# Will this change to a Trainium2 kernel pass its check?

The kernel runs 3 model parts in a row (nomic, lumina, bloom560) on the 8 cores of one Trainium2 chip. It is written with Tile and Bass and kept as a source tree under src/, which a build step joins into one file. The check builds it, runs it in the instruction-level simulator with the race detector on, and compares the outputs with a reference. The source before the change passes.

## The change

~~~diff
--- a/src/bloom/attention.py
+++ b/src/bloom/attention.py
@@ -7,7 +7,7 @@
 def prepare(core):
     t, v = core.t, core.nc.vector
     core.dve.by(v.memset(t["b_Q"][:, :, :], 0.0))
-    core.dve.by(v.memset(t["b_qk"][:, :], 0.0))
+    core.dve.by(v.memset(t["b_qk"][:, :, :, :], 0.0))
     core.dve.by(v.memset(t["b_one"][:, :], 1.0))
     core.dve.by(v.memset(t["b_ones"][:, :], 1.0))
 def loads(core):
@@ -15,16 +15,16 @@
     key = 4 * np.arange(128)[None, :] + np.arange(4)[:, None]
     table = core.nc.inline_tensor((PAST - key).reshape(1, PAST).astype(np.float32))
     after = core.now()
-    core.stream.load("b_alibi", t["b_alibi"][:, :], table[:, :].to_broadcast([32, PAST]), after)
-    for h in range(2):
-        src = core.ins["bloom560_slope"][h:h + 1].unsqueeze(0).to_broadcast([B, 1])
-        core.stream.load("b_slope", t["b_slope"][B * h:B * (h + 1), 0:1], src, after)
+    core.stream.load("b_alibi", t["b_alibi"][:, :], table[:, :].to_broadcast([128, PAST]), after)
+    core.stream.load("b_slope", t["b_slope"][:, :], core.ins["bloom560_slope"].unsqueeze(0).to_broadcast([128, 2]), after)
 def bias(core):
-    t, v = core.t, core.nc.vector
+    t, v, heads = core.t, core.nc.vector, core.c["spread_f32"]
     core.stream.need(v, "b_alibi", "b_slope")
-    stat = t["b_stat"]
-    core.dve.by(v.tensor_scalar_mul(stat[:, SLOPE:SLOPE + 1], t["b_slope"][:, 0:1], -1.0)).wait(v)
-    core.dve.by(v.tensor_scalar_mul(t["b_alibi"][:, :], t["b_alibi"][:, :], stat[:, SLOPE:SLOPE + 1]))
+    slope = t["b_stat"][:, SLOPE:SLOPE + 1]
+    core.dve.by(v.tensor_mul(slope, t["b_slope"][:, 0:1], heads[:, 0:1])).wait(v)
+    core.dve.by(v.scalar_tensor_tensor(slope, t["b_slope"][:, 1:2], heads[:, 64:65], slope, core.alu.mult, core.alu.add)).wait(v)
+    core.dve.by(v.tensor_scalar_mul(slope, slope, -1.0)).wait(v)
+    core.dve.by(v.tensor_scalar_mul(t["b_alibi"][:, :], t["b_alibi"][:, :], slope))
 def scores(core):
     t, v, pe = core.t, core.nc.vector, core.nc.tensor
     core.dve.mark().wait(v)
@@ -33,15 +33,18 @@
     for h in range(2):
         rows = slice(64 * h, 64 * (h + 1))
         core.dve.by(v.tensor_copy(flat[rows, B * h:B * h + 33 * (B - 1) + 1:33], q[rows, :]))
-        ready = core.dve.by(v.tensor_mul(t["b_qk"][rows, B * h:B * (h + 1)], q[rows, :], k[rows, :]))
+        four = lambda view: view[rows, :].unsqueeze(1).to_broadcast([64, 4, B])
+        ready = core.dve.by(v.tensor_mul(t["b_qk"][rows, :, h, :], four(q), four(k)))
     bank, small = core.side.next(), core.side.next()
-    ps = bank.take(pe)[0:32, :]
+    ps = bank.take(pe)
     ready.wait(pe)
     for m in core.kt_ready:
         m.wait(pe)
-    accumulate(core, ps, [(t["b_Q"][:, b, :], t["b_KT"][:, b, :]) for b in range(B)])
-    new = small.take(pe)[0:32, 0:1]
-    done = core.pe.by(accumulate(core, new, [(t["b_qk"][:, :], t["b_one"][:, :])]))
+    for i in range(4):
+        for c in range(4):
+            accumulate(core, ps[32 * c:32 * (c + 1), :], [(t["b_Q"][:, 4 * c + i, :], t["b_KT"][:, 4 * c + i, :])], start=i == 0, stop=i == 3)
+    new = small.take(pe)[:, 0:1]
+    done = core.pe.by(accumulate(core, new, [(t["b_qk"][:, :, :, :].rearrange("p c h b -> p (c h b)"), t["b_one"][:, :])]))
     yield
     stat, sc = t["b_stat"], t["b_scores"]
     done.wait(v)
@@ -56,12 +59,12 @@
     core.dve.by(v.reciprocal(stat[:, INV:INV + 1], stat[:, SUM:SUM + 1])).wait(v)
     core.dve.by(v.tensor_mul(stat[:, NEW:NEW + 1], t["b_P"][:, PAST:PAST + 1], stat[:, INV:INV + 1])).wait(v)
     for i, col in enumerate((INV, NEW)):
-        core.dve.by(v.tensor_scalar_mul(t["b_diag"][:, i, :], core.c["stack16_f32"][0:32, :], stat[:, col:col + 1]))
+        core.dve.by(v.tensor_scalar_mul(t["b_diag"][:, i, :], core.c["pick_f32"], stat[:, col:col + 1]))
     core.p_ready = done
 def mix(core):
     t, v, pe = core.t, core.nc.vector, core.nc.tensor
     bank = core.side.next()
-    ps = half_words(bank.take(pe))[:, 0:128].rearrange("p (j r) -> p j r", r=32)
+    ps = half_words(bank.take(pe))[:, 0:512].rearrange("p (j r) -> p j r", r=128)
     core.p_ready.wait(pe)
     done = core.pe.by(transposes(core, [(ps[:, j, :], t["b_P"][:, 128 * j:128 * (j + 1)]) for j in range(4)]))
     yield
@@ -73,12 +76,13 @@
     core.stream.need(pe, "b_V")
     turned.wait(pe)
     spread = ps[:, 64:64 + 2 * B]
-    accumulate(core, spread, [(core.c["spread_f32"][0:32, :], t["b_diag"][:, :, :].rearrange("p i b -> p (i b)"))])
+    accumulate(core, spread, [(core.c["spread_f32"], t["b_diag"][:, :, :].rearrange("p i b -> p (i b)"))])
     for part in range(4):
         for b in range(4 * part, 4 * part + 4):
             for h in range(2):
+                row = 32 * (b // 4) + B * h + b
                 accumulate(core, ps[64 * h:64 * (h + 1), b:b + 1],
-                           [(t["b_V"][:, b, h, 64 * j:64 * (j + 1)], t["b_PT"][:, j, B * h + b:B * h + b + 1]) for j in range(4)])
+                           [(t["b_V"][:, b, h, 64 * j:64 * (j + 1)], t["b_PT"][:, j, row:row + 1]) for j in range(4)])
         done = core.pe.by(core.last_matmul)
         yield
     done.wait(v)
--- a/src/bloom/out.py
+++ b/src/bloom/out.py
@@ -1,3 +1,4 @@
+from src.common.glu import two_halves
 from src.common.mm import accumulate
 from src.bloom.config import B, D, FT, KD
 from src.bloom.norm import norm
@@ -32,17 +33,11 @@
     bank.give(mark)
     core.hid_ready = core.on_act(t["b_hid"][:, :, :], t["b_pre"][:, :, :], "Gelu_apprx_tanh", (mark,))
 def parts(core, exchange):
-    t, v, pe = core.t, core.nc.vector, core.nc.tensor
+    t, pe = core.t, core.nc.tensor
     core.stream.need(pe, "b_wd")
     core.hid_ready.wait(pe)
-    for j in range(2):
-        cols = slice(512 * j, 512 * (j + 1))
-        bank = core.side.next()
-        ps = bank.take(pe)[0:B, :]
-        done = core.pe.by(accumulate(core, ps, [(t["b_hid"][:, m, :], t["b_wd"][:, m, cols]) for m in range(FT)]))
-        done.wait(v)
-        mark = core.dve.by(v.tensor_copy(t["b_part"][:, cols], ps))
-        bank.give(mark)
+    mark = two_halves(core, core.side.next(), B, [t["b_hid"][:, m, :] for m in range(FT)],
+                      lambda cols: [t["b_wd"][:, m, cols] for m in range(FT)], t["b_part"])
     return exchange.post("b_parts", lambda r: [(to, t["b_parts"][B * r:B * (r + 1), :], t["b_part"][:, :]) for to in range(8)], [mark])
 def total(core, came):
     t, v, pe = core.t, core.nc.vector, core.nc.tensor
--- a/src/bloom/plan.py
+++ b/src/bloom/plan.py
@@ -10,9 +10,9 @@
     Region(core, P_WORK, P_WORK + 6144, (L_FFN, END)).take("b_wqkv", [128, KD, 384], BF16)
     a = Region(core, P_WORK + 9216, S, (L_FFN, END))
     a.take("b_wu", [128, KD, 128 * FT], BF16)
-    a.take("b_scores", [32, PAST + 4], F32)
-    a.take("b_alibi", [32, PAST], F32)
-    a.take("b_P", [32, PAST + 4], BF16)
+    a.take("b_scores", [128, PAST + 4], F32)
+    a.take("b_alibi", [128, PAST], F32)
+    a.take("b_P", [128, PAST + 4], BF16)
     Region(core, F1, WO, (L_FFN, END)).take("b_wd", [128, FT, D], BF16)
     c = Region(core, F2 + 6144 + 3072 + 6528, P, (L_FFN, END))
     c.take("b_wo", [128, KD, 128], BF16)
@@ -31,12 +31,12 @@
     s.take("b_mom", [128, 3, B], F32)
     s.take("b_qkv", [128, 3, B], F32)
     s.take("b_Q", [128, B, 32], BF16)
-    s.take("b_qk", [128, 32], F32)
+    s.take("b_qk", [128, 4, 2, B], F32)
     s.take("b_one", [128, 1], F32)
-    s.take("b_slope", [32, 1], BF16)
-    s.take("b_stat", [32, 8], F32)
-    s.take("b_diag", [32, 2, B], F32)
-    s.take("b_PT", [128, 4, 32], BF16)
+    s.take("b_slope", [128, 2], BF16)
+    s.take("b_stat", [128, 8], F32)
+    s.take("b_diag", [128, 2, B], F32)
+    s.take("b_PT", [128, 4, 128], BF16)
     s.take("b_mix", [128, B], BF16)
     s.take("b_mid", [128, 2, B], F32)
     s.take("b_y", [128, B], F32)
--- a/src/common/attention.py
+++ b/src/common/attention.py
@@ -82,7 +82,9 @@
         self.units, maxima, self.beside = self._plan(order)
         for f in maxima:
             f()
+            self.core.warm(self.product, self.unit // 256)
     def open(self):
+        self.core.warm(self.product, 4)
         self._rows(*self.units[0])
     def run(self):
         units = len(self.units)
@@ -90,7 +92,8 @@
         later = {}
         for u in range(units):
             for kt in range(n):
-                step = kt + LAG if u == 0 else max(kt + LAG, RESUME + kt // 2)
+                resume = RESUME if self.beside[u] else RESUME + 1
+                step = kt + LAG if u == 0 else max(kt + LAG, resume + kt // 2)
                 later.setdefault(u * n + step, []).append((u, kt))
         for u in range(units):
             self.rows_ready.wait(self.core.nc.tensor)
--- a/src/common/consts.py
+++ b/src/common/consts.py
@@ -16,8 +16,8 @@
     stack = {n: (p[:, None] % n == np.arange(n)[None, :]) * 1.0 for n in (16, 32, 64)}
     narrow = dict(ident=np.eye(128), halves=halves, pairs=pairs, heads=(p[:, None] // E == p[None, :] // E) * 1.0,
                   stack32=stack[32], stack64=stack[64], stack16=stack[16])
-    wide = dict(ident=np.eye(128), stack16=stack[16], mean=np.full((128, 128), 1.0 / 1024),
-                spread=(p[:, None] // 16 == p[None, :] // E) * 1.0)
+    wide = dict(ident=np.eye(128), pick=stack[16] * (p[:, None] // 32 == np.arange(16)[None, :] // 4),
+                mean=np.full((128, 128), 1.0 / 1024), spread=(p[:, None] // 16 % 2 == p[None, :] // E) * 1.0)
     return narrow, wide
 def _load(core, region, name, parts):
     table = core.nc.inline_tensor(np.concatenate(list(parts.values()), axis=1).astype(np.float32))
@@ -29,7 +29,7 @@
     for name, a in parts.items():
         core.c[name + suffix] = tile[:, at:at + a.shape[1]]
         at += a.shape[1]
-def load(core, region, epsilons):
+def load(core, region, epsilons, tables):
     v, (narrow, wide) = core.nc.vector, _matrices()
     core.c = {}
     first = {"ident": wide.pop("ident")}
@@ -39,6 +39,7 @@
     core.stream.need(v, "ident_f32")
     core.c["ident"] = ident[:, :]
     core.ident_ready = core.dve.by(v.tensor_copy(ident[:, :], core.c["ident_f32"]))
+    tables()
     staged = _load(core, Region(core, STAGING, STAGING + 2560, (N_PREP, N_PREP)), "const", narrow)
     tile = region.take("const_bf16", list(staged.shape), BF16)
     _name(core, tile, narrow, "")
--- a/src/common/glu.py
+++ b/src/common/glu.py
@@ -22,6 +22,18 @@
     banks[1].give(mark)
     s.give(mark)
     return mark
+def two_halves(core, bank, rows, lhsT, weights, out):
+    pe, v = core.nc.tensor, core.nc.vector
+    ps = bank.take(pe)
+    halves = [(ps[32 * j:32 * j + rows, :], weights(slice(512 * j, 512 * (j + 1)))) for j in range(2)]
+    for k, a in enumerate(lhsT):
+        for half, w in halves:
+            accumulate(core, half, [(a, w[k])], start=k == 0, stop=k == len(lhsT) - 1)
+    core.pe.by(core.last_matmul).wait(v)
+    for j, (half, _) in enumerate(halves):
+        mark = core.dve.by(v.tensor_copy(out[:, 512 * j:512 * (j + 1)], half))
+    bank.give(mark)
+    return mark
 def copy_out(core, on_act, out, ps, done):
     if on_act:
         return core.on_act(out, ps, "Copy", (done,))
--- a/src/lumina/ffn.py
+++ b/src/lumina/ffn.py
@@ -1,5 +1,5 @@
 from concourse import bass
-from src.common.glu import copy_out, tile
+from src.common.glu import copy_out, tile, two_halves
 from src.common.mm import accumulate
 from src.common.sems import Ring, Slot
 from src.lumina.config import BLOCK, EARLY, FT, KD, NEXT, PAIR
@@ -50,16 +50,12 @@
             units.load(2)
     return mark
 def early(core, exchange, ready):
-    t, pe, v = core.t, core.nc.tensor, core.nc.vector
+    t, pe = core.t, core.nc.tensor
     ready.wait(pe)
     core.stream.need(pe, "l_d0", "l_d1")
-    for j in range(2):
-        cols = slice(512 * j, 512 * (j + 1))
-        bank = core.side.next()
-        ps = bank.take(pe)[0:NEXT, :]
-        pairs = [(t["l_hidb"][:, m, :], core.l_units.view["d", m // 2][:, m % 2, cols]) for m in range(EARLY)]
-        mark = copy_out(core, False, t["l_bpart"][:, cols], ps, core.pe.by(accumulate(core, ps, pairs)))
-        bank.give(mark)
+    units = core.l_units.view
+    mark = two_halves(core, core.side.next(), NEXT, [t["l_hidb"][:, m, :] for m in range(EARLY)],
+                      lambda cols: [units["d", m // 2][:, m % 2, cols] for m in range(EARLY)], t["l_bpart"])
     return exchange.post("l_bparts", lambda r: [(to, t["l_bparts"][NEXT * r:NEXT * (r + 1), :], t["l_bpart"][:, :]) for to in range(8)], [mark])
 PIECES = ((0, 512), (512, 512), (1024, 256), (1280, 256))
 def _down(core, units, which, cols, ps, between):
--- a/src/nomic/inputs.py
+++ b/src/nomic/inputs.py
@@ -19,7 +19,7 @@
     for side, h in enumerate((pid & 1, (pid + 1) & 1)):
         for n, name in enumerate(("nomic_cos", "nomic_sin")):
             tab = core.ins[name]
-            load("tables", t["n_cs"][:, n, 5 * side:5 * side + 4, :], _side(tab[256:, :], h, 4).rearrange("i p c -> p i c"))
+            load("tables", t["n_cs"][:, n, 5 * side:5 * side + 4, :], _side(tab[256:, :], h, 128))
             load("tables", t["n_cs"][:, n, 5 * side + 4, :], _side(tab[0:256, :], h, 1)[0])
 def _projections(core, pid, names):
     w = core.t["n_wqkv"]
--- a/src/nomic/prep.py
+++ b/src/nomic/prep.py
@@ -44,7 +44,8 @@
         at = 4 * BLOCK * (tile // 5)
         out = t["n_tabT"][:, :, at:at + 4 * BLOCK].rearrange("p r (i j) -> p r i j", j=BLOCK)
         if count == 4:
-            pairs = [(out[:, r, :, 0:MAIN], ps.rearrange("p (i r c) -> p r i c", i=4, r=2)[:, r]) for r in range(2)]
+            pairs = [(out[:, r, :, 0:MAIN].rearrange("p i (q j) -> p i q j", j=4),
+                      ps.rearrange("p (j r i q) -> p r i q j", j=4, r=2, i=4)[:, r]) for r in range(2)]
         else:
             pairs = [(out[:, r, :, MAIN:], ps.rearrange("p (r i j) -> p r i j", r=2, i=4)[:, r]) for r in range(2)]
         marks = [_moved(core, n % 2 == 0, o, s, done) for o, s in pairs]
--- a/src/schedule.py
+++ b/src/schedule.py
@@ -35,8 +35,7 @@
 from src.nomic import prep, qkv as n_qkv
 from src.nomic.config import D, MAIN, REST, T, UNIT
 def begin(core, region):
-    consts.load(core, region, (1e-05, 1e-06))
-    n_in.tables(core)
+    consts.load(core, region, (1e-05, 1e-06), lambda: n_in.tables(core))
     n_in.early(core)
     core.params = Params(core, region)
     for name in ("g_a", "b_a", "g_m", "b_m"):
~~~

## Review

The change moves table loads and adds warm calls, and it edits the begin function of schedule.py. In what order do the stages of begin run?

~~~text
$ cat -n src/schedule.py | sed -n '1,80p'
1	from functools import partial
2	from concourse import mybir
3	from src.bloom import attention as b_att
4	from src.bloom import cache as b_cache
5	from src.bloom import out as b_out
6	from src.bloom import plan as b_plan
7	from src.bloom import qkv as b_qkv
8	from src.common import consts
9	from src.common.arena import Region
10	from src.common.core import BF16, F32, Core
11	from src.common.exchange import Exchange
12	from src.common.layout import LOW, W
13	from src.common.params import Params
14	from src.common.rope import Rope
15	from src.common.stages import END, N_PREP
16	from src.lumina import attention as l_att
17	from src.lumina import ffn as l_ffn
18	from src.lumina import finish as l_fin
19	from src.lumina import fold as l_fold
20	from src.lumina import handover as l_hand
21	from src.lumina import inputs as l_in
22	from src.lumina import mod as l_mod
23	from src.lumina import out_proj as l_out
24	from src.lumina import plan as l_plan
25	from src.lumina import prep as l_prep
26	from src.lumina import qkv as l_qkv
27	from src.lumina.config import EARLY, FT, UNIT as L_UNIT
28	from src.lumina.ffn import PIECES
29	from src.nomic import attention as n_att
30	from src.nomic import ffn as n_ffn
31	from src.nomic import finish as n_fin
32	from src.nomic import inputs as n_in
33	from src.nomic import out_proj as n_out
34	from src.nomic import plan as n_plan
35	from src.nomic import prep, qkv as n_qkv
36	from src.nomic.config import D, MAIN, REST, T, UNIT
37	def begin(core, region):
38	    consts.load(core, region, (1e-05, 1e-06))
39	    n_in.tables(core)
40	    n_in.early(core)
41	    core.params = Params(core, region)
42	    for name in ("g_a", "b_a", "g_m", "b_m"):
43	        core.params.vector(f"n_{name}", core.ins[f"nomic_{name}"])
44	    l_in.vectors(core)
45	    b_cache.vectors(core)
46	    n_in.late(core)
47	    l_in.tables(core)
48	    l_in.projections(core)
49	def nomic(core, exchange):
50	    pe, v, act = core.nc.tensor, core.nc.vector, core.nc.scalar
51	    core.zeros_ready = core.dve.by(v.memset(core.t["zeros"][:, :], 0.0))
52	    padded = n_att.surround(core)
53	    core.warm(core.banks.slot[4], 8)
54	    core.ident_ready.wait(pe)
55	    turn = core.banks.ring(6, 7)
56	    prep.turn_x(core, turn, range(5))
57	    ready = prep.tables(core)
58	    prep.turn_x(core, turn, range(5, 10))
59	    prep.turn_tables(core, turn, ready)
60	    core.cast()
61	    core.mark_all(pe, v)
62	    rope = Rope(core, core.t["n_rope_at"], UNIT, "halves", core.banks.ring(0, 1), core.banks.ring(2, 3))
63	    core.stream.need(pe, "w_kA", "w_qA", "w_B")
64	    jobs = [n_qkv.keys_a(core, c) for c in range(4)] + [n_qkv.queries_a(core, c) for c in range(2)] + [n_qkv.single_b(core, c) for c in range(4)]
65	    vring = core.banks.ring(4, 5)
66	    for i, job in enumerate(jobs):
67	        rope.run(job)
68	        if i:
69	            n_qkv.value(core, vring, i - 1)
70	    rope.flush()
71	    n_qkv.value(core, vring, 9)
72	    core.params.turn(core.banks.slot[4])
73	    core.params.ready.wait(act)
74	    scond = l_mod.condition(core)
75	    core.pin_table()
76	    core.dve.mark().wait(pe)
77	    padded.wait(pe)
78	    n_in.ffn(core, core.now())
79	    l_in.modulation(core)
80	    att = n_att.bound(core)
~~~

The change adds warm calls to common/attention.py. Which slots does it use?

~~~text
$ cat -n src/common/attention.py | sed -n '1,80p'
1	from functools import partial
2	from concourse import mybir
3	from src.common.banks import BANK
4	from src.common.core import BF16, F32
5	from src.common.mm import accumulate
6	from src.common.sems import Ring, Slot
7	SCALE = 0.125
8	MAXROWS = slice(64, 66)
9	LAG, RESUME = 2, 5
10	def constants(KT, QT, V):
11	    return [(KT[64:128, :, :], 0.0), (QT[64:128, :, :], 0.0), (V[:, :, :, 64:128], 1.0), (KT[MAXROWS, :, :], -1.0)]
12	class Attention:
13	    def __init__(self, core, region, sums_region, queries, unit, keys, rows_on_dve):
14	        self.core, self.queries, self.unit, self.keys = core, queries, unit, keys
15	        self.tiles, self.per_head = keys // 128, queries // unit
16	        self.width = keys // (2 * -(-keys // (2 * BANK)))
17	        self.parts = keys // (2 * self.width)
18	        self.rows_on_dve = rows_on_dve
19	        qt = queries // 128
20	        self.part = region.take("att_part", [128, qt, 2 * self.parts, 3], F32)
21	        self.top = region.take("att_top", [128, qt, 3], F32)
22	        self.split = region.take("att_split", [128, qt, 2], BF16)
23	        self.scaled = []
24	        self.probs = Ring(Slot(region.take(f"att_p{i}", [128, unit], BF16)) for i in range(7))
25	        self.sums = Slot(sums_region.take("att_sums", [64, unit], F32))
26	    def bind(self, KT, QT, KA, QA, V, dest, wide, narrow, product):
27	        self.KT, self.QT, self.KA, self.QA, self.V, self.dest = KT, QT, KA, QA, V, dest
28	        self.wide, self.narrow, self.product = wide, narrow, product
29	    def _tiles(self, j):
30	        return range(-(-j * self.unit // 128), -(-(j + 1) * self.unit // 128))
31	    def _pair(self, q, p):
32	        at = p * self.width
33	        rows = (slice(0, 64), slice(64, 128))
34	        self._maxima([(self.QA[r, 128 * q:128 * (q + 1)], self.KA[r, at:at + self.width]) for r in rows], self.part[:, q, p, 0:2], "X")
35	    def _single(self, q, p):
36	        keys = [slice((2 * p + b) * self.width, (2 * p + b + 1) * self.width) for b in range(2)]
37	        self._maxima([(self.QT[:, 2, 128 * q:128 * (q + 1)], self.KT[:, 2, k]) for k in keys], self.part[:, q, p, 2:3], "XY")
38	    def _maxima(self, operands, out, axes):
39	        core, v = self.core, self.core.nc.vector
40	        slot = self.wide.next()
41	        pair = slot.take(core.nc.tensor)
42	        for b, (lhsT, rhs) in enumerate(operands):
43	            inst = accumulate(core, pair[:, b, 0:self.width], [(lhsT, rhs)])
44	        core.pe.by(inst).wait(v)
45	        slot.give(core.dve.by(v.tensor_reduce(out, pair[:, :, 0:self.width], getattr(mybir.AxisListType, axes), mybir.AluOpType.max)))
46	    def _rows(self, h, j):
47	        core, v, pe = self.core, self.core.nc.vector, self.core.nc.tensor
48	        first, last = self._tiles(j)[0], self._tiles(j)[-1] + 1
49	        parts = self.parts * (2 if h < 2 else 1)
50	        core.dve.mark().wait(v)
51	        top = self.part[:, first:last, 0, h]
52	        if parts > 1:
53	            top = self.top[:, first:last, h]
54	            view = self.part[:, first:last, 0:parts, h]
55	            core.dve.by(v.tensor_reduce(top, view, mybir.AxisListType.X, mybir.AluOpType.max)).wait(v)
56	        core.dve.by(v.tensor_copy(self.split[:, first:last, 0], top)).wait(v)
57	        ready = core.dve.by(v.tensor_sub(self.split[:, first:last, 1], top, self.split[:, first:last, 0]))
58	        slot = self.wide.next()
59	        pair = slot.take(pe)
60	        ready.wait(pe)
61	        for q in range(first, last):
62	            at = 128 * (q - first)
63	            inst = core.nc.tensor.matmul(pair[0:2, 0, at:at + 128], lhsT=self.split[:, q, :], rhs=core.c["ident"],
64	                                         start=True, stop=True)
65	        done = core.pe.by(inst)
66	        out, in_ = self.QT[MAXROWS, h, 128 * first:128 * last], pair[0:2, 0, 0:128 * (last - first)]
67	        if self.rows_on_dve:
68	            done.wait(v)
69	            mark = core.dve.by(v.tensor_copy(out, in_))
70	        else:
71	            mark = core.on_act(out, in_, "Copy", (done,))
72	        slot.give(mark)
73	        self.rows_ready = mark
74	    def _plan(self, order):
75	        a, b = order
76	        units = [(2, a), (2, b)] + [(h, j) for j in order for h in range(2)]
77	        pairs = {j: [partial(self._pair, q, p) for q in self._tiles(j) for p in range(2 * self.parts)] for j in order}
78	        singles = {j: [partial(self._single, q, p) for q in self._tiles(j) for p in range(self.parts)] for j in order}
79	        third, half = len(pairs[a]) // 4, len(pairs[b]) // 2
80	        return units, singles[a], [singles[b] + pairs[a][:third], pairs[a][third:], pairs[b][:half], pairs[b][half:], [], []]
~~~

The schedule showed core.warm called on a bank slot at line 53. What does core.warm write in the PSUM bank, and what does it wait on?

~~~text
$ cat -n src/common/core.py | sed -n '1,43p'
1	from concourse import mybir
2	from src.common.arena import Arena
3	from src.common.banks import Banks
4	from src.common.sems import Count
5	from src.common.stream import Stream
6	F32, BF16 = mybir.dt.float32, mybir.dt.bfloat16
7	class Core:
8	    def __init__(self, tc, ins):
9	        nc = self.nc = tc.nc
10	        self.tc, self.ins = tc, {name: tensor[:] for name, tensor in ins.items()}
11	        self.pe, self.act, self.dve = Count(tc, "pe"), Count(tc, "act"), Count(tc, "dve")
12	        self.arena = Arena(nc)
13	        self.banks = Banks(nc)
14	        self.pool = Count(tc, "pool")
15	        landed = {}
16	        self.stream, self.front = Stream(tc, nc.sync, "stream", 12, landed), Stream(tc, nc.scalar, "front", 12, landed)
17	        self.t, self.dram, self.counts, self.alu = {}, {}, {}, mybir.AluOpType
18	    def place(self, name, shape, dtype, offset, life):
19	        self.t[name] = self.arena.place(name, shape, dtype, offset, life)
20	        return self.t[name]
21	    def count(self, name):
22	        if name not in self.counts:
23	            self.counts[name] = Count(self.tc, name)
24	        return self.counts[name]
25	    def now(self):
26	        return [c.mark() for c in (self.pe, self.act, self.dve)]
27	    def mark_all(self, *engs):
28	        for m in self.now():
29	            for eng in engs:
30	                m.wait(eng)
31	    def warm(self, bank, n):
32	        ps = bank.take(self.nc.tensor)
33	        self.zeros_ready.wait(self.nc.tensor)
34	        for _ in range(n):
35	            self.nc.tensor.matmul(ps, lhsT=self.t["zeros"][:, 0:128], rhs=self.t["zeros"][:, :], start=True, stop=True)
36	    def pin_table(self):
37	        self.nc.scalar.preload_act_table_set("natural_log_exp_and_others")
38	    def on_pool(self, inst):
39	        return self.pool.by(inst)
40	    def on_act(self, out, in_, func="Copy", after=(), **kw):
41	        for m in after:
42	            m.wait(self.nc.scalar)
43	        return self.act.by(self.nc.scalar.activation(out, in_, getattr(mybir.ActivationFunctionType, func), **kw))
~~~

The attention lines showed give with a mark after take on an engine. How do Slot and Ring in sems.py order takers against the last giver?

~~~text
$ cat -n src/common/sems.py | sed -n '1,36p'
1	class Mark:
2	    def __init__(self, count, n):
3	        self.count, self.n = count, n
4	    def wait(self, eng):
5	        self.count.wait(eng, self.n)
6	class Count:
7	    def __init__(self, tc, name):
8	        self.sem, self.n, self.passed = tc.alloc_semaphore(name), 0, {}
9	    def by(self, inst, step=1):
10	        inst.then_inc(self.sem, step)
11	        self.n += step
12	        return Mark(self, self.n)
13	    def mark(self):
14	        return Mark(self, self.n)
15	    def wait(self, eng, n):
16	        key = str(eng.engine)
17	        if n > self.passed.get(key, 0):
18	            eng.wait_ge(self.sem, n)
19	            self.passed[key] = n
20	class Slot:
21	    def __init__(self, view):
22	        self.view, self.owed = view, []
23	    def take(self, *engs):
24	        for mark in self.owed:
25	            for eng in engs:
26	                mark.wait(eng)
27	        return self.view
28	    def give(self, *marks):
29	        self.owed = list(marks)
30	class Ring:
31	    def __init__(self, slots):
32	        self.slots, self.turn = list(slots), 0
33	    def next(self):
34	        slot = self.slots[self.turn % len(self.slots)]
35	        self.turn += 1
36	        return slot
~~~

The change edits consts.py to load the nomic tables between two constant tables. Where does consts.py load the constants, and where does it wait for them?

~~~text
$ cat -n src/common/consts.py | sed -n '1,50p'
1	import numpy as np
2	from src.common.arena import Region
3	from src.common.core import BF16, F32
4	from src.common.layout import WO
5	from src.common.stages import N_PREP
6	E = 64
7	STAGING = WO + 33664
8	def _matrices():
9	    p = np.arange(128)
10	    halves = np.zeros((128, 128))
11	    pairs = np.zeros((128, 128))
12	    for m in range(128):
13	        e = m % E
14	        halves[m + 32 if e < 32 else m - 32, m] = -1.0 if e < 32 else 1.0
15	        pairs[m ^ 1, m] = -1.0 if e % 2 == 0 else 1.0
16	    stack = {n: (p[:, None] % n == np.arange(n)[None, :]) * 1.0 for n in (16, 32, 64)}
17	    narrow = dict(ident=np.eye(128), halves=halves, pairs=pairs, heads=(p[:, None] // E == p[None, :] // E) * 1.0,
18	                  stack32=stack[32], stack64=stack[64], stack16=stack[16])
19	    wide = dict(ident=np.eye(128), stack16=stack[16], mean=np.full((128, 128), 1.0 / 1024),
20	                spread=(p[:, None] // 16 == p[None, :] // E) * 1.0)
21	    return narrow, wide
22	def _load(core, region, name, parts):
23	    table = core.nc.inline_tensor(np.concatenate(list(parts.values()), axis=1).astype(np.float32))
24	    tile = region.take(name, list(table.shape), F32)
25	    core.front.load(name, tile[:, :], table[:, :])
26	    return tile
27	def _name(core, tile, parts, suffix):
28	    at = 0
29	    for name, a in parts.items():
30	        core.c[name + suffix] = tile[:, at:at + a.shape[1]]
31	        at += a.shape[1]
32	def load(core, region, epsilons):
33	    v, (narrow, wide) = core.nc.vector, _matrices()
34	    core.c = {}
35	    first = {"ident": wide.pop("ident")}
36	    _name(core, _load(core, region, "ident_f32", first), first, "_f32")
37	    narrow.pop("ident")
38	    ident = region.take("ident_bf16", [128, 128], BF16)
39	    core.stream.need(v, "ident_f32")
40	    core.c["ident"] = ident[:, :]
41	    core.ident_ready = core.dve.by(v.tensor_copy(ident[:, :], core.c["ident_f32"]))
42	    staged = _load(core, Region(core, STAGING, STAGING + 2560, (N_PREP, N_PREP)), "const", narrow)
43	    tile = region.take("const_bf16", list(staged.shape), BF16)
44	    _name(core, tile, narrow, "")
45	    _name(core, _load(core, region, "const_f32", wide), wide, "_f32")
46	    core.cast = lambda: (core.stream.need(v, "const"), core.dve.by(v.tensor_copy(tile[:, :], staged[:, :])))
47	    eps = region.take("const_eps", [128, len(epsilons)], F32)
48	    for i, e in enumerate(epsilons):
49	        core.dve.by(v.memset(eps[:, i:i + 1], e))
50	        core.c[f"eps{e}"] = eps[:, i:i + 1]
~~~

Open hazards: warm on the product bank, the order of tables against const. Which banks form product, wide and narrow for nomic?

~~~text
$ cat -n src/nomic/attention.py | sed -n '1,33p'
1	from src.common.attention import Attention, constants
2	from src.common.heads import head_slots
3	from src.nomic.config import BLOCK, OWN, T, UNIT
4	def surround(core):
5	    t, pool = core.t, core.nc.gpsimd
6	    for view, value in [*constants(t["n_KT"], t["n_QT"], t["n_V"]), (t["l_ones"][:, :], 1.0)]:
7	        core.pool.mark().wait(pool)
8	        mark = core.on_pool(pool.memset(view, value))
9	    return mark
10	def bound(core):
11	    t = core.t
12	    att = Attention(core, t["n_att_at"], t["n_sums_at"], OWN, UNIT, T, rows_on_dve=True)
13	    def dest(h, cols):
14	        return t["n_mixA"][64 * h:64 * (h + 1), cols] if h < 2 else t["n_mixB"][:, cols]
15	    att.bind(t["n_KT"], t["n_QT"], t["n_KA"], t["n_QA"], t["n_V"], dest, core.banks.wide(0, 2), core.banks.ring(4, 5, 6), core.banks.slot[7])
16	    return att
17	def send(core, exchange, scaled):
18	    t = core.t
19	    def moves(which, blocks):
20	        def of(r):
21	            g, h = divmod(r, 2)
22	            pair, (tile, row) = head_slots(g)
23	            out = []
24	            for i in blocks:
25	                cols = slice(BLOCK * i, BLOCK * (i + 1))
26	                if which == "A":
27	                    out.append((2 * i + h, t["n_mixT"][:, pair, :], t["n_mixA"][:, cols]))
28	                else:
29	                    out.append((2 * i + h, t["n_mixT"][row:row + 64, tile, :], t["n_mixB"][:, cols]))
30	            return out
31	        return of
32	    return [exchange.post("n_mix_b", moves("B", range(4)), [scaled[1]]), exchange.post("n_mix_a0", moves("A", range(2)), [scaled[3]]),
33	            exchange.post("n_mix_a1", moves("A", range(2, 4)), [scaled[5]])]
~~~

consts.py line 25 loads through core.front and line 39 waits through core.stream.need on the vector engine. How does stream.py assign semaphores to loads and let need find them?

~~~text
$ cat -n src/common/stream.py | sed -n '1,21p'
1	from src.common.sems import Count
2	class Stream:
3	    def __init__(self, tc, eng, name, ring, landed):
4	        self.eng, self.issued, self.landed = eng, 0, landed
5	        self.counts = [Count(tc, f"{name}{i}") for i in range(ring)]
6	    def load(self, name, out, in_, after=()):
7	        count = self.counts[self.issued % len(self.counts)]
8	        self.issued += 1
9	        count.wait(self.eng, count.n)
10	        for m in after:
11	            m.wait(self.eng)
12	        mark = count.by(self.eng.dma_start(out=out, in_=in_), 16)
13	        self.landed.setdefault(name, []).append(mark)
14	        return mark
15	    def hold(self, *marks):
16	        for m in marks:
17	            m.wait(self.eng)
18	    def need(self, eng, *names):
19	        for name in names:
20	            for m in self.landed[name]:
21	                m.wait(eng)
~~~

schedule.py lines 38 and 39 load constants before nomic tables. Which queue, side split and destination do tables in nomic/inputs.py use, and what do early and late load after it?

~~~text
$ cat -n src/nomic/inputs.py | sed -n '1,47p'
1	from concourse import bass
2	from src.common.heads import columns
3	from src.nomic.config import D, MAIN, REST
4	def early(core):
5	    t, load, pid = core.t, core.stream.load, core.pid
6	    sides = (pid & 1, (pid + 1) & 1)
7	    for side, h in enumerate(sides):
8	        mains = _side(core.ins["nomic_x"][256:, :], h, 4).rearrange("i p c -> p i c")
9	        for i in (0, 2):
10	            load(f"x{5 * side + i}", t["n_x_nat"][:, 5 * side + i:5 * side + i + 2, 0:D], mains[:, i:i + 2, :])
11	        load(f"x{5 * side + 4}", t["n_x_nat"][:, 5 * side + 4, 0:D], _side(core.ins["nomic_x"][0:256, :], h, 1)[0])
12	        if side == 0:
13	            _projections(core, pid, ("w_kA", "w_qA"))
14	    _projections(core, pid, ("w_B", "w_v"))
15	def _side(rows, h, tiles):
16	    return rows.rearrange("(two i p) c -> two i p c", two=2, i=tiles)[bass.ds(h, 1)].squeeze(0)
17	def tables(core):
18	    t, load, pid = core.t, core.front.load, core.front_pid
19	    for side, h in enumerate((pid & 1, (pid + 1) & 1)):
20	        for n, name in enumerate(("nomic_cos", "nomic_sin")):
21	            tab = core.ins[name]
22	            load("tables", t["n_cs"][:, n, 5 * side:5 * side + 4, :], _side(tab[256:, :], h, 4).rearrange("i p c -> p i c"))
23	            load("tables", t["n_cs"][:, n, 5 * side + 4, :], _side(tab[0:256, :], h, 1)[0])
24	def _projections(core, pid, names):
25	    w = core.t["n_wqkv"]
26	    pair, single = columns((pid >> 1) & 1)
27	    views = {n: core.ins[f"nomic_w_{n}"].rearrange("(k p) c -> p k c", p=128) for n in "qkv"}
28	    for name, at, source, first, n in (("w_kA", 0, "k", pair, 128), ("w_qA", 128, "q", pair, 128), ("w_B", 256, "q", single, 64),
29	                                       ("w_B", 320, "k", single, 64), ("w_v", 384, "v", pair, 128), ("w_v", 512, "v", single, 64)):
30	        if name in names:
31	            core.stream.load(name, w[:, :, at:at + n], views[source][:, :, bass.ds(first, n)])
32	def late(core):
33	    ins, t, load, block = core.ins, core.t, core.stream.load, (core.pid & 1) * 4 + ((core.pid >> 1) & 3)
34	    load("n_x_own", t["n_x_main"][:, :], ins["nomic_x"][bass.ds(256 + block * MAIN, MAIN), :])
35	    load("n_x_own", t["n_x_rest"][:, :], ins["nomic_x"][bass.ds(block * REST, REST), :])
36	    load("n_wo", t["n_wo"][:, :, :], ins["nomic_w_o"].rearrange("(k p) c -> p k c", p=128))
37	    for i, name in enumerate(("g_a", "b_a", "g_m", "b_m")):
38	        load("n_rows", t["n_rows"][:, i, :], ins[f"nomic_{name}"].unsqueeze(0).to_broadcast([128, D]))
39	    _matrix(core, "gate", ())
40	def _matrix(core, name, after):
41	    out, view = core.t[f"n_w{name[0]}"], core.ins[f"nomic_w_{name}"].rearrange("(k p) c -> p k c", p=128)
42	    n = out.shape[1] // 2
43	    for i in range(2):
44	        core.stream.load(f"n_w{name[0]}", out[:, n * i:n * (i + 1), :], view[:, n * i:n * (i + 1), :], after)
45	def ffn(core, after):
46	    for name in ("up", "down"):
47	        _matrix(core, name, after)
~~~

The change rewrites how nomic/prep.py unfolds the turned tables in the PSUM bank. Which rows of the source tables end up in which column before the change?

~~~text
$ cat -n src/nomic/prep.py | sed -n '1,51p'
1	from src.common.banks import half_words
2	from src.common.core import BF16
3	from src.common.mm import transposes
4	from src.nomic.config import BLOCK, D, KD, MAIN, REST
5	def _places(tensor, tile):
6	    side, i = divmod(tile, 5)
7	    at = 4 * BLOCK * side
8	    if i < 4:
9	        return tensor[:, :, at + BLOCK * i:at + BLOCK * i + MAIN]
10	    return tensor[:, :, at:at + 4 * BLOCK].rearrange("p k (i j) -> p k i j", j=BLOCK)[:, :, :, MAIN:]
11	def _moved(core, on_dve, out, in_, done):
12	    if on_dve:
13	        done.wait(core.nc.vector)
14	        return core.dve.by(core.nc.vector.tensor_copy(out, in_))
15	    return core.on_act(out, in_, "Copy", (done,))
16	def tables(core):
17	    v, cs, x = core.nc.vector, core.t["n_cs"], core.t["n_x_nat"]
18	    core.stream.need(v, "tables")
19	    for n in range(2):
20	        out = x[:, :, D + 128 * n:D + 128 * (n + 1)].rearrange("p t (r c) -> p t r c", c=32)
21	        core.dve.by(v.tensor_copy(out, cs[:, n, :, :].unsqueeze(2).to_broadcast([128, 10, 4, 32])))
22	    return core.dve.mark()
23	def turn_x(core, ring, tiles):
24	    t, pe = core.t, core.nc.tensor
25	    for tile in tiles:
26	        core.stream.need(pe, f"x{tile - tile % 5 % 2 if tile % 5 < 4 else tile}")
27	        bank = ring.next()
28	        ps = half_words(bank.take(pe))[:, 0:D].rearrange("p (k c) -> p k c", c=128)
29	        done = core.pe.by(transposes(core, [(ps[:, k, :], t["n_x_nat"][:, tile, 128 * k:128 * (k + 1)]) for k in range(KD)]))
30	        out = _places(t["n_xT"], tile)
31	        src = ps if tile % 5 < 4 else ps.rearrange("p k (i j) -> p k i j", j=REST)
32	        bank.give(_moved(core, tile % 2 == 0, out, src, done))
33	        core.warm(core.banks.slot[4], 2)
34	def turn_tables(core, ring, ready):
35	    t, pe = core.t, core.nc.tensor
36	    ready.wait(pe)
37	    for n, tile in enumerate((0, 5, 4, 9)):
38	        count = 4 if tile % 5 == 0 else 1
39	        bank = ring.next()
40	        ps = half_words(bank.take(pe))[:, 0:256 * count]
41	        moves = [(ps[:, 256 * i + 128 * r:256 * i + 128 * (r + 1)], t["n_x_nat"][:, tile + i, D + 128 * r:D + 128 * (r + 1)])
42	                 for i in range(count) for r in range(2)]
43	        done = core.pe.by(transposes(core, moves))
44	        at = 4 * BLOCK * (tile // 5)
45	        out = t["n_tabT"][:, :, at:at + 4 * BLOCK].rearrange("p r (i j) -> p r i j", j=BLOCK)
46	        if count == 4:
47	            pairs = [(out[:, r, :, 0:MAIN], ps.rearrange("p (i r c) -> p r i c", i=4, r=2)[:, r]) for r in range(2)]
48	        else:
49	            pairs = [(out[:, r, :, MAIN:], ps.rearrange("p (r i j) -> p r i j", r=2, i=4)[:, r]) for r in range(2)]
50	        marks = [_moved(core, n % 2 == 0, o, s, done) for o, s in pairs]
51	        bank.give(marks[-1])
~~~

nomic/prep.py and inputs.py agree on row 4P+j if MAIN is 128; the loads of a stream take its 12 semaphores in turn. Who needs const, and what are MAIN, UNIT and n_cs?

~~~text
$ grep -rnE '"const|n_cs"|^(NEXT|MAIN|BLOCK|UNIT|EARLY|PAIR|OWN|D|T)[A-Z_0-9, ]* = |stream\.need\(|slope|pick_table|gather_x' src
src/bloom/config.py:11:    "bloom560_w_o": (None, ABH), "bloom560_b_o": (ABH,), "bloom560_slope": (ABH,),
src/bloom/plan.py:36:    s.take("b_slope", [32, 1], BF16)
src/bloom/attention.py:6:TOP, SUM, INV, NEW, SLOPE = range(5)
src/bloom/attention.py:20:        src = core.ins["bloom560_slope"][h:h + 1].unsqueeze(0).to_broadcast([B, 1])
src/bloom/attention.py:21:        core.stream.load("b_slope", t["b_slope"][B * h:B * (h + 1), 0:1], src, after)
src/bloom/attention.py:24:    core.stream.need(v, "b_alibi", "b_slope")
src/bloom/attention.py:26:    core.dve.by(v.tensor_scalar_mul(stat[:, SLOPE:SLOPE + 1], t["b_slope"][:, 0:1], -1.0)).wait(v)
src/bloom/attention.py:73:    core.stream.need(pe, "b_V")
src/bloom/cache.py:13:    core.stream.need(pe, "b_K")
src/bloom/qkv.py:4:def gather_x(core, came, x2_came):
src/bloom/qkv.py:26:    core.stream.need(pe, "b_wqkv")
src/bloom/out.py:8:    core.stream.need(pe, "b_wo")
src/bloom/out.py:23:    core.stream.need(pe, "b_wu")
src/bloom/out.py:36:    core.stream.need(pe, "b_wd")
src/bloom/out.py:49:    core.stream.need(pe, "b_bias")
src/schedule.py:63:    core.stream.need(pe, "w_kA", "w_qA", "w_B")
src/schedule.py:126:    yield from b_qkv.gather_x(core, parts_came, next_came[1])
src/common/params.py:23:        core.stream.need(pe, "params")
src/common/consts.py:39:    core.stream.need(v, "ident_f32")
src/common/consts.py:42:    staged = _load(core, Region(core, STAGING, STAGING + 2560, (N_PREP, N_PREP)), "const", narrow)
src/common/consts.py:43:    tile = region.take("const_bf16", list(staged.shape), BF16)
src/common/consts.py:45:    _name(core, _load(core, region, "const_f32", wide), wide, "_f32")
src/common/consts.py:46:    core.cast = lambda: (core.stream.need(v, "const"), core.dve.by(v.tensor_copy(tile[:, :], staged[:, :])))
src/common/consts.py:47:    eps = region.take("const_eps", [128, len(epsilons)], F32)
src/nomic/config.py:1:T, D, FF, E = 1280, 768, 3072, 64
src/nomic/config.py:4:MAIN, REST = 128, 32
src/nomic/config.py:5:BLOCK = MAIN + REST
src/nomic/config.py:6:OWN = 4 * BLOCK
src/nomic/config.py:7:UNIT = 2 * BLOCK
src/nomic/inputs.py:22:            load("tables", t["n_cs"][:, n, 5 * side:5 * side + 4, :], _side(tab[256:, :], h, 4).rearrange("i p c -> p i c"))
src/nomic/inputs.py:23:            load("tables", t["n_cs"][:, n, 5 * side + 4, :], _side(tab[0:256, :], h, 1)[0])
src/nomic/plan.py:38:    e.take("n_cs", [128, 2, 10, 32], BF16, (N_PREP, N_PREP))
src/nomic/ffn.py:6:OWN, SIB, RESTS = slice(0, MAIN), slice(MAIN, 2 * MAIN), slice(2 * MAIN, UNIT)
src/nomic/ffn.py:9:    core.stream.need(pe, "n_wg", "n_wu")
src/nomic/ffn.py:34:    core.stream.need(core.nc.tensor, "n_wd")
src/nomic/out_proj.py:9:    core.stream.need(pe, "n_wo", "n_x_own")
src/nomic/out_proj.py:56:    core.stream.need(v, "n_rows")
src/nomic/qkv.py:21:    core.stream.need(pe, "w_v")
src/nomic/prep.py:17:    v, cs, x = core.nc.vector, core.t["n_cs"], core.t["n_x_nat"]
src/nomic/prep.py:18:    core.stream.need(v, "tables")
(53 lines in all)
~~~

No printed line waits for const_f32. const_f32 moves from front load 2 to front load 10 behind the tables. Which lines name const_f32 or load through front, whose semaphore reuse might have waited for it?

~~~text
$ grep -rnE 'front|const_f32|_f32"\]|_load\(' src
src/bloom/norm.py:9:    done = core.pe.by(accumulate(core, ps, [(core.c["mean_f32"], src[:, :, :].rearrange("p k b -> p (k b)"))]))
src/bloom/attention.py:59:        core.dve.by(v.tensor_scalar_mul(t["b_diag"][:, i, :], core.c["stack16_f32"][0:32, :], stat[:, col:col + 1]))
src/bloom/attention.py:76:    accumulate(core, spread, [(core.c["spread_f32"][0:32, :], t["b_diag"][:, :, :].rearrange("p i b -> p (i b)"))])
src/bloom/out.py:59:            pe.matmul(ps[:, 128 * i:128 * (i + 1)], lhsT=t["b_x"][:, k, :], rhs=core.c["ident_f32"], start=False, stop=False, skip_group_check=True)
src/schedule.py:216:        core.pid, core.front_pid = nc.sync.partition_id(), nc.scalar.partition_id()
src/common/core.py:16:        self.stream, self.front = Stream(tc, nc.sync, "stream", 12, landed), Stream(tc, nc.scalar, "front", 12, landed)
src/common/consts.py:22:def _load(core, region, name, parts):
src/common/consts.py:25:    core.front.load(name, tile[:, :], table[:, :])
src/common/consts.py:36:    _name(core, _load(core, region, "ident_f32", first), first, "_f32")
src/common/consts.py:41:    core.ident_ready = core.dve.by(v.tensor_copy(ident[:, :], core.c["ident_f32"]))
src/common/consts.py:42:    staged = _load(core, Region(core, STAGING, STAGING + 2560, (N_PREP, N_PREP)), "const", narrow)
src/common/consts.py:45:    _name(core, _load(core, region, "const_f32", wide), wide, "_f32")
src/nomic/inputs.py:18:    t, load, pid = core.t, core.front.load, core.front_pid
src/lumina/out_proj.py:64:        inst = pe.transpose(ps[:, k, :], t["l_x2"][0:NEXT, 128 * k:128 * (k + 1)], core.c["ident_f32"][0:NEXT, 0:NEXT])
~~~

The const_f32 load is named in consts.py line 45 and in no need; front carries loads from consts.py and nomic/inputs.py, eleven in total. Does any other DMA use the scalar queue, whose later wait would cover const_f32 once it is last?

~~~text
$ grep -rnE 'dma_start|remote_|\.landed|dma\(|scalar\.(dma|wait|drain|sem)|engine=|collective' src
src/schedule.py:222:        nc.sync.dma_start(out=outs[0][:, :], in_=core.dram["n_y0"][:, :])
src/schedule.py:224:            nc.sync.dma_start(out=outs[1][:, first:first + n], in_=core.dram[f"l_y1{q}"][:, :])
src/schedule.py:225:        nc.sync.dma_start(out=outs[2][:, :], in_=core.t["b_out"][:, :])
src/common/stream.py:4:        self.eng, self.issued, self.landed = eng, 0, landed
src/common/stream.py:12:        mark = count.by(self.eng.dma_start(out=out, in_=in_), 16)
src/common/stream.py:13:        self.landed.setdefault(name, []).append(mark)
src/common/stream.py:20:            for m in self.landed[name]:
src/common/exchange.py:51:            pool.remote_dma_fused(batch, local_sem=self.left.sem)
~~~

The src grep answered no: core.front loads come from consts.py line 25 and nomic/inputs.py lines 22 and 23; the others use sync or pool. Does the run report the const_f32 read as unordered?

## Verdict

1. The change moves the eight table loads (inputs.py 19-23) ahead of const and const_f32 on the front queue.
2. The greps for const_f32 and _f32 show no wait naming const_f32. Front holds 3 + 8 = 11 loads against 12 semaphores (core.py 16), so no reuse waits either.
3. Before, prep.py 18 waited for tables, issued after const_f32, which likely ordered it by queue. Now const_f32 is last; cast waits for const alone (consts.py 46).
4. Reads follow: lumina/out_proj.py 64 uses ident_f32, waited at consts.py 39, while norm.py 9 and the new bias read const_f32 unguarded. This weighs most: likely a data race.
5. Table layout: with P = 32i+q and MAIN 128, row 4P+j = 128i+4q+j reaches column 160i+4q+j of its side's part of n_tabT (BLOCK is 160); closed.
6. Warm on bank 7 takes its owed marks (core.py 32, sems.py 23) before any product; closed for owed marks.

Forecast: data race.

## The check

~~~text
tile_stack_nomic_lumina_bloom560.py: 47 modules, 2161 lines
E   concourse.bass_interp.WorkerRaceCondition: Worker process crashed during simulation: 1 (exit code 1)
E   Worker 1 raised bass_rust.RaceCondition: Single-core race (core 0)
E   READ(timed_kernel/const_f32_263) without proper synchronization with prior op WRITE(timed_kernel/const_f32_263) that updates front10 to 16, but this READ only waited on front10 >= 0. The prior op is SDMA packets on HWDGE queue of Activation (qActDynamicHW) engines 0,1,2,3,4,5,6,7,8,9,10,11,12,13,14,15 (#10 on engine 0).
E   Prior Instruction I-264 : ACT DMACopy out=[dt.float32@timed_kernel/const_f32_263_set:[[272, 128], [1, 272]]] in=[dt.float32@timed_kernel/table_262_set:[[272, 128], [1, 272]]] queue=qActDynamicHW mode=Copy oob_is_err=True cce_op=AluOpType.bypass single_packet=False ant_dge_precooked=True  update:S[front10]+=16 layer=timed_kernel
E   Current Instruction I-3801 :  PE Matmult wait:S[dve]>=342 out=[dt.float32@psum_all_set+1024:[[4096, 128], [1, 128]]] in=[dt.float32@timed_kernel/b_x_216_set:[[128, 128], [1, 128]], dt.float32@timed_kernel/const_f32_263_set+16:[[272, 128], [1, 128]]] start_tensor_calc=True stop_tensor_calc=True tile_size=(128, 128) tile_position=(0, 0)  update:S[pe]++1 layer=timed_kernel
E   Prior WRITE AP: PhysicalAccessPattern(ap=[[272, 128], [1, 272]], offset=0, dtype=dt.float32, dynamic_ap_info=None, memref='timed_kernel/const_f32_263', memsetref='timed_kernel/const_f32_263_set', shape_register=None, bass_ap=None)
E   Current READ AP: PhysicalAccessPattern(ap=[[272, 128], [1, 128]], offset=16, dtype=dt.float32, dynamic_ap_info=None, memref='timed_kernel/const_f32_263', memsetref='timed_kernel/const_f32_263_set', shape_register=None, bass_ap=None)
E   Shadow view of prior WRITE:29
E   Shadow view of current READ:2324
E   Prior Instruction Traceback:
E     File "test_sim_stack_nomic_lumina_bloom560.py", line 1161, in test_tile_stack_nomic_lumina_bloom560
E       _rtest()
E     File "test_sim_stack_nomic_lumina_bloom560.py", line 867, in test_tile_stack_nomic_lumina_bloom560
E       _ret = tile_stack_nomic_lumina_bloom560_kernel(tc, ins, outs)
E     File "src/main.py:8, in tile_stack_nomic_lumina_bloom560_kernel
E       schedule__run(tc, ins, outs)
E     File "src/schedule.py:216, in schedule__run
E       schedule__begin(core, region)
E     File "src/schedule.py:38, in schedule__begin
E       common_consts__load(core, region, (1e-05, 1e-06), lambda: nomic_inputs__tables(core))
E     File "src/common/consts.py:46, in common_consts__load
E       common_consts___name(core, common_consts___load(core, region, "const_f32", wide), wide, "_f32")
E     File "src/common/consts.py:25, in common_consts___load
E       core.front.load(name, tile[:, :], table[:, :])
E     File "src/common/stream.py:12, in load
E       mark = count.by(self.eng.dma_start(out=out, in_=in_), 16)
E   Current Instruction Traceback:
E     File "test_sim_stack_nomic_lumina_bloom560.py", line 1161, in test_tile_stack_nomic_lumina_bloom560
E       _rtest()
E     File "test_sim_stack_nomic_lumina_bloom560.py", line 867, in test_tile_stack_nomic_lumina_bloom560
E       _ret = tile_stack_nomic_lumina_bloom560_kernel(tc, ins, outs)
E     File "src/main.py:8, in tile_stack_nomic_lumina_bloom560_kernel
E       schedule__run(tc, ins, outs)
E     File "src/schedule.py:217, in schedule__run
E       schedule__lumina(core, exchange, *schedule__nomic(core, exchange))
E     File "src/schedule.py:185, in schedule__lumina
E       hid = lumina_ffn__hidden(core, core.l_units, range(lumina_config__EARLY, lumina_config__FT), between)
E     File "src/lumina/ffn.py:46, in lumina_ffn__hidden
E       mark = common_glu__tile(core, units.lhsT("g", m), units.lhsT("u", m), [t["l_H"][:, k, 0:width] for k in range(lumina_config__KD)], width, core.l_silu, dests, between)
E     File "src/common/glu.py:13, in common_glu__tile
...
E       done = core.pe.by(common_mm__accumulate(core, ps, [(core.c["mean_f32"], src[:, :, :].rearrange("p k b -> p (k b)"))]))
E     File "src/common/mm.py:4, in common_mm__accumulate
E       inst = core.nc.tensor.matmul(out, lhsT=lhsT, rhs=rhs, start=start and i == 0, stop=stop and i == last, **kw)
E   caused by RuntimeError: in instruction I-3801: OpDebugInfo(OpDebugInfoData { op_name: None, tensorizer_id: None, filename: Some("tile_stack_nomic_lumina_bloom560.py"), lineno: Some(321), bass_funcname: Some("common_mm__accumulate"), kernel_name: Some("test_tile_stack_nomic_lumina_bloom560:timed_kernel"), 
1 failed
~~~

## Finding the cause

The run confirmed the data race: the matmul at I-3801 reads const_f32 with front10 waited at 0 only. Where does the changed consts.py now issue the tables, const and const_f32, and what does cast wait for before its copy?

~~~text
$ cat -n src/common/consts.py | sed -n '32,53p'
32	def load(core, region, epsilons, tables):
33	    v, (narrow, wide) = core.nc.vector, _matrices()
34	    core.c = {}
35	    first = {"ident": wide.pop("ident")}
36	    _name(core, _load(core, region, "ident_f32", first), first, "_f32")
37	    narrow.pop("ident")
38	    ident = region.take("ident_bf16", [128, 128], BF16)
39	    core.stream.need(v, "ident_f32")
40	    core.c["ident"] = ident[:, :]
41	    core.ident_ready = core.dve.by(v.tensor_copy(ident[:, :], core.c["ident_f32"]))
42	    tables()
43	    staged = _load(core, Region(core, STAGING, STAGING + 2560, (N_PREP, N_PREP)), "const", narrow)
44	    tile = region.take("const_bf16", list(staged.shape), BF16)
45	    _name(core, tile, narrow, "")
46	    _name(core, _load(core, region, "const_f32", wide), wide, "_f32")
47	    core.cast = lambda: (core.stream.need(v, "const"), core.dve.by(v.tensor_copy(tile[:, :], staged[:, :])))
48	    eps = region.take("const_eps", [128, len(epsilons)], F32)
49	    for i, e in enumerate(epsilons):
50	        core.dve.by(v.memset(eps[:, i:i + 1], e))
51	        core.c[f"eps{e}"] = eps[:, i:i + 1]
~~~

consts.py line 46 now issues const_f32 as the last front load, behind the tables of line 42 and const of line 43, and cast in line 47 waits for const alone. Does a wait for const_f32 in cast, carried on to the tensor engine by mark_all in schedule.py (line 61 in the listing before the change), order the read?

The message names the write of const_f32 on the Activation queue, which raises front10 to 16, and the matmul of mean_f32 from norm.py line 9, which waited only on front10 >= 0. The change set it off in consts.py line 42: tables() now runs before the loads of const and const_f32. Before, const_f32 was the third front load and the eight tables followed it on the same queue, so the vector engine's wait for tables in prep.py line 18 likely ordered it too. Now const_f32 is load index 10, after the tables and const; cast waits for const alone in line 47, and no line of src/ names const_f32 in a need or issues a later front load whose semaphore reuse could wait for it.

~~~diff
--- a/src/common/consts.py
+++ b/src/common/consts.py
@@ -44,7 +44,7 @@
     tile = region.take("const_bf16", list(staged.shape), BF16)
     _name(core, tile, narrow, "")
     _name(core, _load(core, region, "const_f32", wide), wide, "_f32")
-    core.cast = lambda: (core.stream.need(v, "const"), core.dve.by(v.tensor_copy(tile[:, :], staged[:, :])))
+    core.cast = lambda: (core.stream.need(v, "const", "const_f32"), core.dve.by(v.tensor_copy(tile[:, :], staged[:, :])))
     eps = region.take("const_eps", [128, len(epsilons)], F32)
     for i, e in enumerate(epsilons):
         core.dve.by(v.memset(eps[:, i:i + 1], e))
~~~

The kernel likely passes: the vector engine waits for const_f32 before the cast copy, the mark of that copy reaches the tensor engine through mark_all in schedule.py (line 61 in the listing before the change), and the later reads of mean, spread and pick follow it. The tables still load ahead of both constants.

~~~text
tile_stack_nomic_lumina_bloom560.py: 47 modules, 2161 lines
Relative error of output 0 in the simulator: 4.426e-03
Relative error of output 1 in the simulator: 5.024e-03
Relative error of output 2 in the simulator: 6.356e-03
1 passed
~~~

## Why

In src/common/consts.py the change calls tables() before the loads of const and const_f32, so const_f32 becomes the last load of the front stream, on the Activation queue. The need in cast named only const, and no other need named const_f32. The run reported a RaceCondition: the matmul of mean_f32 read const_f32 having waited only on front10 >= 0, while its load raises front10 to 16. With the new load order kept, adding const_f32 to the need in cast made the check pass. The runs do not isolate what ordered the read before the change; the vector engine's wait for tables, then loaded after const_f32, is the likely cover. In these runs const_f32 held with its own wait in cast, and failed without it.

Read before the verdict: src/schedule.py:1-80, src/common/attention.py:1-80, src/common/core.py:1-43, src/common/sems.py:1-36, src/common/consts.py:1-50, src/nomic/attention.py:1-33, src/common/stream.py:1-21, src/nomic/inputs.py:1-47, src/nomic/prep.py:1-51.
